# Will this change to a Trainium2 kernel pass its check?

The kernel runs 3 model parts in a row (loftr, citri, dsdec) on the 8 cores of one Trainium2 chip. It is written with Tile and Bass and kept as a source tree under src/, which a build step joins into one file. The check builds it, runs it in the instruction-level simulator with the race detector on, and compares the outputs with a reference. The source before the change passes.

## The change

~~~diff
--- a/src/citri/out.py
+++ b/src/citri/out.py
@@ -7,9 +7,6 @@
     nc.scalar.wait_ge(k.pe, n.pe + 1)
     nc.scalar.copy(a.y1r[:], a.bf(6)).then_inc(mark, 1)
     return n._replace(pe=n.pe + 1)
-def stored(k, every, out):
-    own = [(out[96:212, :], k.a.y1r[0:116, :]), (out[0:12, :], k.a.y1r[116:128, :])]
-    return own + [(out[first:last, :], every[first:last, :]) for first, last in ((12, 96), (212, 300), (300, 1024))]
 def places(k, every):
     return [[(every[96 + 116 * r:212 + 116 * r, :], k.a.y1r[0:116, :]), (every[12 * r:12 * r + 12, :], k.a.y1r[116:128, :])] for r in range(8)]
 
--- a/src/common/kernel.py
+++ b/src/common/kernel.py
@@ -7,7 +7,7 @@
 RING = 8
 SMALL = "gains taps citri dsdec edge x0 x1 loftr keys values issued latent bdown"
 SECTIONS = "state dense pair gate attend project mlp final"
-MARKS = "begun norm3 state gate kvs qs mixs os hid3 pair y0 y0r y1r h3 parts rows1 y1 out0 out1 out2 out3"
+MARKS = "begun keep0 keep1 norm3 state gate kvs qs mixs os hid3 pair y0 y0r y1r h3 parts rows1 y1 out0 out1 out2 out3"
 ROWS = "y0 y1 fs"
 class Kernel:
     def __init__(self, tc, ins, outs):
@@ -19,7 +19,7 @@
         self.ring = [tc.alloc_semaphore(f"ring{i}") for i in range(RING)]
         self.go = tc.alloc_semaphore("go")
         self.small, self.fin, self.mark = sems("small", SMALL), sems("fin", SECTIONS), sems("mark", MARKS)
-        self.far, self.sent = sems("far", ROWS, fresh=True), sems("sent", ROWS + " pair")
+        self.far, self.sent, self.own = sems("far", ROWS, fresh=True), sems("sent", ROWS + " pair"), sems("own", "y0 y1")
         self.pair = sems("pair", "credit h3 parts", fresh=True)
         self.y0 = tc.nc.dram_tensor("y0_every", [1280, 512], BF)
         self.y1 = tc.nc.dram_tensor("y1_every", [1024, 1024], BF)
--- a/src/common/rows.py
+++ b/src/common/rows.py
@@ -14,17 +14,20 @@
             arm_sends(k, arm, *one)
         for sem, count in ends if arm.logical % 8 else ():
             k.nc.gpsimd.wait_ge(sem, engines(arm) * count)
-def landed(k, every, far, count, mark):
+def keep(k, places, own, ready):
+    k.nc.sync.wait_ge(*ready)
+    for dst, src in places[0]:
+        k.nc.sync.dma_start(out=dst, in_=src).then_inc(own, 16)
+def landed(k, every, far, count, own, mark):
     sp = k.nc.sync
     sp.clobber_nop([sp.lower_ap(every[:, :])])
-    sp.wait_ge(far, arrivals(count))
+    for sem, value in ((far, arrivals(count)), own):
+        sp.wait_ge(sem, value)
     sp.nop().then_inc(mark, 1)
-def store(k, pieces, send=None):
-    first = k.nc.sync.partition_id() == 0
-    for out, src in pieces:
-        store = k.nc.sync.dma_start(out=out, in_=src, cond=first, max_dma_last_dim=512)
-        if send:
-            order = mybir.DependencyInfo(mybir.DependencyClass.Sync, mybir.DependencyReason.DATA)
-            k.tc.add_manual_dep(store.ins, send.ins.name, order, reason="behind the send")
+def store(k, every, out, send=None):
+    store = k.nc.sync.dma_start(out=out, in_=every, cond=k.nc.sync.partition_id() == 0, max_dma_last_dim=512)
+    if send:
+        order = mybir.DependencyInfo(mybir.DependencyClass.Sync, mybir.DependencyReason.DATA)
+        k.tc.add_manual_dep(store.ins, send.ins.name, order, reason="behind the send")
     k.tc.no_sync_barrier()
 
--- a/src/loftr/out.py
+++ b/src/loftr/out.py
@@ -14,9 +14,6 @@
         k.nc.scalar.wait_ge(k.pe, pe - 1 + min(i, 1))
         k.nc.scalar.copy(k.a.y0r[row:row + m, min(i, 1), :], k.a.bf(bank)[:m, at:at + 512]).then_inc(k.act, 1)
     return n._replace(act=n.act + len(pieces))
-def stored(k, every, out):
-    own = [(out[first:first + n, :], k.a.y0r[row:row + n, t, :]) for first, n, row, t in ((96, 116, 0, 0), (0, 12, 32, 1), (1024, 32, 0, 1))]
-    return own + [(out[first:last, :], every[first:last, :]) for first, last in ((12, 96), (1056, 1280), (212, 600), (600, 1024))]
 def places(k, every):
     return [[(every[96 + 116 * r:212 + 116 * r, :], k.a.y0r[0:116, 0, :]), (every[12 * r:12 * r + 12, :], k.a.y0r[32:44, 1, :]),
                (every[1024 + 32 * r:1056 + 32 * r, :], k.a.y0r[0:32, 1, :])] for r in range(8)]
--- a/src/schedule.py
+++ b/src/schedule.py
@@ -132,6 +132,7 @@
         consts.warm(k, 6, 10)
         n = cache.latents(k, n, 3, ((4, 0, 0), (5, 7, 0), (4, 0, 1)))
         n = out2.turn(k, n, g.dve, k.mark.y1r)
+        consts.warm(k, 1, 14)
         close(k, n, "gate")
     return n
 def fourth(k, n):
@@ -153,6 +154,7 @@
         n = b = weights.bias(k, n, 0)
         n = e = weights.powers(k, n, 0, b.dve)
         n = v = scores.past(k, n, 1, range(5))
+        consts.warm(k, 7, 16)
         n = f = weights.factors(k, n, 0, e.act)
         n = c = weights.turn(k, n, 0, f.dve)
         n = weights.maximum(k, n, 1, v.pe)
@@ -165,6 +167,7 @@
         n = c = weights.turn(k, n, 1, f.dve)
         n = context.context(k, n, 0, (2, 3), ())
         n = context.context(k, n, 1, range(4), ((k.dve, c.dve),))
+        consts.warm(k, 7, 6)
         n = context.copies(k, n, n.pe)
         n = context.mix(k, n, k.mark.mixs)
         consts.warm(k, 3, 24)
@@ -178,14 +181,18 @@
     n, *two = second(k, n)
     pair.norm(k, lambda arm: rows.arm_sends(k, arm, out.places(k, k.y0), k.far.y0, k.sent.y0, ((k.mark.y0r, 1),)), k.y0[:, :], a.y0r[:])
     stream.release(k)
+    with solo(k, "keep0", k.y0[:, :], a.y0r[:]):
+        rows.keep(k, out.places(k, k.y0), k.own.y0, (k.mark.y0r, 1))
+        k.nc.sync.nop().then_inc(k.mark.keep0, 1)
+    k.tc.no_sync_barrier()
     n = half(k, n, *two)
     gate.gather(k)
     stream.release(k)
     pair.parts(k, n)
     n = third(k, n)
     with solo(k, "y0", k.y0[:, :]):
-        rows.landed(k, k.y0, k.far.y0, 3, k.mark.y0)
-    rows.store(k, out.stored(k, k.y0, k.outs[0]))
+        rows.landed(k, k.y0, k.far.y0, 3, (k.own.y0, 48), k.mark.y0)
+    rows.store(k, k.y0[:, :], k.outs[0][:, :])
     query3.scatter(k)
     stream.release(k)
     with solo(k, "rows1", k.y1[:, :], a.y1r[:]):
@@ -193,6 +200,10 @@
         k.nc.gpsimd.nop().then_inc(k.mark.rows1, 1)
     k.tc.no_sync_barrier()
     n = fourth(k, n)
+    with solo(k, "keep1", k.y1[:, :], a.y1r[:]):
+        rows.keep(k, out2.places(k, k.y1), k.own.y1, (k.mark.y1r, 1))
+        k.nc.sync.nop().then_inc(k.mark.keep1, 1)
+    k.tc.no_sync_barrier()
     oproj3.gather_mix(k)
     with section(k, "project", "34", plan3.PROJECT, ("os", 1, "os")):
         n = oproj3.oproj(k, n, k.mark.os)
@@ -208,11 +219,10 @@
         consts.warm(k, 6, 24)
         close(k, n, "mlp")
     with solo(k, "y1", k.y1[:, :]):
-        rows.landed(k, k.y1, k.far.y1, 2, k.mark.y1)
-    *early, late = out2.stored(k, k.y1, k.outs[1])
-    rows.store(k, early)
+        rows.landed(k, k.y1, k.far.y1, 2, (k.own.y1, 32), k.mark.y1)
+    rows.store(k, k.y1[0:300, :], k.outs[1][0:300, :])
     sent = mlp3.gather_hidden(k)
-    rows.store(k, [late], sent)
+    rows.store(k, k.y1[300:1024, :], k.outs[1][300:1024, :], sent)
     with section(k, "final", "01234", plan3.FINAL, *((f"out{q}", 1, f"y2r{q}") for q in range(4))):
         n = d = down3.down(k, n)
         final.send(k, d)
~~~

## Review

The change moves each core's own rows into y0_every and y1_every through new keep sections. How do lines 1 to 80 of src/schedule.py order the sections?

~~~text
$ cat -n src/schedule.py | sed -n '1,80p'
1	from src.citri import conv, down, gate, pair, up
2	from src.citri import load as load2
3	from src.citri import norm as norm2
4	from src.citri import out as out2
5	from src.citri import plan as plan2
6	from src.common import consts, rows, stream
7	from src.common.kernel import START
8	from src.common.sections import close, section, solo
9	from src.dsdec import cache, context, final, latent, scores, vectors, weights
10	from src.dsdec import down as down3
11	from src.dsdec import load as load3
12	from src.dsdec import mlp as mlp3
13	from src.dsdec import oproj as oproj3
14	from src.dsdec import plan as plan3
15	from src.dsdec import query as query3
16	from src.loftr import kv, load, mlp, norm, oproj, out, query, state
17	from src.loftr import plan as plan1
18	def first(k):
19	    with section(k, "state", "01234567", plan1.STATE, ("state", 4, "ssend")):
20	        load.start(k)
21	        n = consts.fixed(k, START)
22	        k.nc.tensor.wait_ge(k.dve, 1)
23	        consts.warm(k, 3, 60)
24	        n, ready = norm.run(k, n)
25	        n = p = kv.project(k, n, ready)
26	        consts.warm(k, 5, 12)
27	        n = kv.counts(k, n)
28	        n = kv.activate(k, n, p.pe)
29	        n = kv.state(k, n, k.mark.state)
30	        n = query.project(k, n)
31	        n = load2.taps(k, n)
32	        n = load2.columns(k, n)
33	        n = load.columns(k, n)
34	        n = consts.means(k, n)
35	        n = state.blank(k, n)
36	        close(k, n, "state")
37	    return n
38	def between(k, b, bank):
39	    before = []
40	    def wait(n):
41	        before.append(n.pe)
42	        return cache.turned(k, n, b, (bank,))
43	    return wait, lambda n: cache.copied(k, n, b, (bank,), before[0], alone=True)
44	def second(k, n):
45	    a = k.a
46	    with section(k, "dense", "4567", plan1.DENSE + plan2.DENSE, ("begun", 1, "h3 y0r"), ("norm3", 1, "wup", "0123")):
47	        stream.behind(k, 1)
48	        n = vectors.columns(k, n)
49	        n = mlp.bias(k, n)
50	        n = norm2.bias(k, n)
51	        n = conv.diagonals(k, n, range(8))
52	        n = down.begin(k, n)
53	        stream.run(k, plan1.WMUP, [*load.weights(k, "w_mup", "w_mdown"), load3.cache(k, 0)])
54	        consts.warm(k, 5, 38)
55	        n = state.total(k, n)
56	        n = query.mix(k, n)
57	        n = o = oproj.run(k, n)
58	        n = mlp.norm(k, n, *between(k, 0, (3, 4, 0, 0)))
59	        n = mlp.up(k, n)
60	        n = vectors.turn(k, n)
61	        n = mlp.down(k, n)
62	        stream.run(k, plan2.WUP, load2.second(k, o.pe))
63	        stream.run(k, plan3.WUK, [load3.keys(k), *(load3.cache(k, b) for b in range(1, 3)), load3.queries(k)])
64	        down.bias(k)
65	        n, ready = conv.edges(k, n)
66	        n = conv.run(k, n, ready)
67	        c = n.pe
68	        n = vectors.blank(k, n)
69	        k.nc.gpsimd.nop().then_inc(k.mark.begun, 1)
70	        pe, one, two = [], ((4, 6, n.act + 5, 0),), []
71	        def fill(i, n):
72	            pe.append(n.pe)
73	            if i == 0:
74	                return out.copy(k, out.turn(k, n), n.pe + 2, (0,))
75	            if i == 1:
76	                return cache.turned(k, n, 1, one)
77	            if i == 2:
78	                n = cache.copied(k, n, 1, one, pe[1], alone=True)
79	                two.append((7, 4, 0, n.dve))
80	                return n
~~~

Lines 1 to 80 show the sections "state" and "dense" and the begun mark, but not the surroundings of keep0 and keep1. What do lines 81 to 160 of src/schedule.py run in the gate?

~~~text
$ cat -n src/schedule.py | sed -n '81,160p'
81	            k.nc.scalar.wait_ge(k.act, n.act)
82	            k.nc.scalar.nop().then_inc(k.mark.norm3, 1)
83	            k.nc.scalar.preload_act_table_set("gelu_apprx_tanh_and_others")
84	            return out.copy(k, cache.turned(k, n, 2, two), pe[0] + 2, (1, 2))
85	        n = norm2.run(k, n, c, fill)
86	        k.nc.vector.wait_ge(k.dve, n.dve)
87	        k.nc.vector.nop().then_inc(k.mark.h3, 1)
88	        k.nc.scalar.wait_ge(k.act, n.act)
89	        k.nc.scalar.nop().then_inc(k.mark.y0r, 1)
90	        close(k, n, "dense")
91	    k.tc.no_sync_barrier()
92	    return n, pe[3], two
93	def half(k, n, pe, two):
94	    with section(k, "pair", "01237", plan2.PAIR, ("gate", 3, "e2s psend", "45")):
95	        n = vectors.pad(k, n, k.a.wgate)
96	        dve = n.dve
97	        n = cache.copied(k, n, 2, two, pe)
98	        n = up.run(k, n, True, dve)
99	        n = vectors.gains(k, n, k.a.wq3, 0, 384, stream.landed(k, plan3.WQ))
100	        before = n.act
101	        stream.behind(k, 2)
102	        stream.run(k, plan3.LAT[3], [load3.cache(k, 3), load3.cache(k, 4), load3.rotary(k), load2.excite(k)])
103	        load3.latent(k)
104	        n = up.run(k, n, False, free=[before - 3 + b for b in range(4)], between=down.rows(k, n, before))
105	        n = n._replace(pe=n.pe + 1)
106	        n = gate.sums(k, n, k.mark.gate)
107	        m, act = n, n.act
108	        n = down.partial(k, n, range(1), act)
109	        n = gate.squeeze(k, n, k.mark.gate)
110	        n = vectors.gains(k, n, k.a.wkv, 0, 72, (k.small.latent, 16))
111	        n = down.partial(k, n, range(1, 8), act)
112	        close(k, n, "pair")
113	    return n
114	def third(k, n):
115	    a = k.a
116	    with section(k, "gate", "01234567", plan3.GATE, ("kvs", 1, "kvs"), ("qs", 2, "qs y1r")):
117	        stream.behind(k, 3)
118	        stream.run(k, plan3.LAT[5], load3.third(k))
119	        n = down.own(k, n, range(5))
120	        t = cache.turn_keys(k, n, 5)
121	        n = gate.excite(k, t, lambda n: cache.copy_keys(k, n, 5, t.pe))
122	        n = w = down.own(k, n, range(5, 8))
123	        n = gate.forward(k, n)
124	        n = q = query3.project(k, n)
125	        n = h = down.scaled(k, n, w.pe)
126	        query3.latents(k, n, q.pe, q.act, k.mark.kvs)
127	        n = down.received(k, n)
128	        n = query3.absorb(k, n, q, k.mark.qs)
129	        k.nc.tensor.wait_ge(k.mark.qs, 2)
130	        n = cache.rotary(k, n, (1, 2, 3))
131	        n = g = down.gated(k, n, h.act)
132	        consts.warm(k, 6, 10)
133	        n = cache.latents(k, n, 3, ((4, 0, 0), (5, 7, 0), (4, 0, 1)))
134	        n = out2.turn(k, n, g.dve, k.mark.y1r)
135	        close(k, n, "gate")
136	    return n
137	def fourth(k, n):
138	    with section(k, "attend", "01234567", plan3.ATTEND, ("mixs", 1, "mixs")):
139	        stream.behind(k, 4)
140	        stream.run(k, plan3.WUV + 3, load3.fourth(k))
141	        t = latent.turn(k, n)
142	        n = p = scores.pack(k, t)
143	        n = final.blank(k, n)
144	        n = vectors.pad(k, n, k.a.wupg)
145	        n = g = latent.gains(k, n, t.pe)
146	        k.nc.tensor.wait_ge(k.act, p.act)
147	        k.nc.tensor.wait_ge(k.dve, p.dve)
148	        n = scores.past(k, n, 0, range(2))
149	        n = key = latent.sums(k, n)
150	        n = u = scores.past(k, n, 0, range(2, 5))
151	        n = weights.maximum(k, n, 0, u.pe)
152	        n = scores.new(k, n, key.dve)
153	        n = b = weights.bias(k, n, 0)
154	        n = e = weights.powers(k, n, 0, b.dve)
155	        n = v = scores.past(k, n, 1, range(5))
156	        n = f = weights.factors(k, n, 0, e.act)
157	        n = c = weights.turn(k, n, 0, f.dve)
158	        n = weights.maximum(k, n, 1, v.pe)
159	        n = b = weights.bias(k, n, 1)
160	        n = x = latent.back(k, n, key.dve)
~~~

The surroundings of keep0 and keep1 are still not shown. What order do lines 161 to 240 of src/schedule.py give the pair, gate, landing, store and final steps?

~~~text
$ cat -n src/schedule.py | sed -n '161,240p'
161	        consts.warm(k, 7, 8)
162	        n = e = weights.powers(k, n, 1, b.dve)
163	        n = context.context(k, n, 0, (0, 1), ((k.act, c.act), (k.dve, x.dve)))
164	        n = f = weights.factors(k, n, 1, e.act)
165	        n = c = weights.turn(k, n, 1, f.dve)
166	        n = context.context(k, n, 0, (2, 3), ())
167	        n = context.context(k, n, 1, range(4), ((k.dve, c.dve),))
168	        n = context.copies(k, n, n.pe)
169	        n = context.mix(k, n, k.mark.mixs)
170	        consts.warm(k, 3, 24)
171	        close(k, n, "attend")
172	    return n
173	def run(k):
174	    a = k.a
175	    n = first(k)
176	    state.gather(k)
177	    stream.release(k)
178	    n, *two = second(k, n)
179	    pair.norm(k, lambda arm: rows.arm_sends(k, arm, out.places(k, k.y0), k.far.y0, k.sent.y0, ((k.mark.y0r, 1),)), k.y0[:, :], a.y0r[:])
180	    stream.release(k)
181	    n = half(k, n, *two)
182	    gate.gather(k)
183	    stream.release(k)
184	    pair.parts(k, n)
185	    n = third(k, n)
186	    with solo(k, "y0", k.y0[:, :]):
187	        rows.landed(k, k.y0, k.far.y0, 3, k.mark.y0)
188	    rows.store(k, out.stored(k, k.y0, k.outs[0]))
189	    query3.scatter(k)
190	    stream.release(k)
191	    with solo(k, "rows1", k.y1[:, :], a.y1r[:]):
192	        rows.send(k, (out2.places(k, k.y1), k.far.y1, k.sent.y1, ((k.mark.y1r, 1),)))
193	        k.nc.gpsimd.nop().then_inc(k.mark.rows1, 1)
194	    k.tc.no_sync_barrier()
195	    n = fourth(k, n)
196	    oproj3.gather_mix(k)
197	    with section(k, "project", "34", plan3.PROJECT, ("os", 1, "os")):
198	        n = oproj3.oproj(k, n, k.mark.os)
199	        consts.warm(k, 3, 32)
200	        close(k, n, "project")
201	    oproj3.gather_o(k)
202	    stream.release(k)
203	    with section(k, "mlp", "2356", plan3.MLP, ("hid3", 1, "hid3")):
204	        stream.behind(k, 5)
205	        stream.run(k, plan3.WDOWN, load3.sixth(k))
206	        n = mlp3.norm(k, n)
207	        n = mlp3.gate(k, n, k.mark.hid3)
208	        consts.warm(k, 6, 24)
209	        close(k, n, "mlp")
210	    with solo(k, "y1", k.y1[:, :]):
211	        rows.landed(k, k.y1, k.far.y1, 2, k.mark.y1)
212	    *early, late = out2.stored(k, k.y1, k.outs[1])
213	    rows.store(k, early)
214	    sent = mlp3.gather_hidden(k)
215	    rows.store(k, [late], sent)
216	    with section(k, "final", "01234", plan3.FINAL, *((f"out{q}", 1, f"y2r{q}") for q in range(4))):
217	        n = d = down3.down(k, n)
218	        final.send(k, d)
219	        k.nc.gpsimd.wait_ge(k.sent.pair, 48)
220	        consts.warm(k, 1, 30)
221	        n = final.total(k, n)
222	        close(k, n, "final")
223	    for q in range(4):
224	        k.nc.scalar.dma_start(out=k.outs[2][:, q * 512:q * 512 + 512], in_=k.a.y2r[q][:])
~~~

Lines 1 to 80 show that section and solo come from src/common/sections.py, but not what they do. How do section, solo and close order the engines, the tiles and the marks?

~~~text
$ cat -n src/common/sections.py | sed -n '1,80p'
1	CLOSERS = 4
2	def section(k, name, banks, names, *ready):
3	    done = {(getattr(k.fin, name), CLOSERS): k.a.pick(names, banks)} | {(getattr(k.mark, m), value): k.a.pick(*what) for m, value, *what in ready}
4	    return k.tc.tile_critical(name=name, done=done)
5	def solo(k, mark, *tensors):
6	    return k.tc.tile_critical(name=mark, done={(getattr(k.mark, mark), 1): list(tensors)})
7	def close(k, n, name):
8	    for engine, sem, count in ((k.nc.tensor, k.pe, n.pe), (k.nc.scalar, k.act, n.act), (k.nc.vector, k.dve, n.dve), (k.nc.gpsimd, k.pool, n.pool)):
9	        engine.wait_ge(sem, count)
10	        engine.nop().then_inc(getattr(k.fin, name), 1)
~~~

These files show the order: keep0 lands between the sends of pair.norm and the section "pair", keep1 after "attend", and the done marks of solo free y0r and y1r. On which engine do run, behind and release of src/common/stream.py issue and wait, and what would keep0 and keep1 hold up there?

~~~text
$ cat -n src/common/stream.py | sed -n '1,60p'
1	from src.common.kernel import RING
2	def run(k, first, loads):
3	    sp = k.nc.sync
4	    for i, (out, src, credits) in enumerate(loads, first):
5	        if i >= RING:
6	            sp.wait_ge(k.ring[i % RING], 16 * (i // RING))
7	        for sem, value in credits:
8	            sp.wait_ge(sem, value)
9	        sp.dma_start(out=out, in_=src).then_inc(k.ring[i % RING], 16)
10	def landed(k, i):
11	    return k.ring[i % RING], 16 * (i // RING + 1)
12	def wait(engine, k, i):
13	    engine.wait_ge(*landed(k, i))
14	def release(k):
15	    k.tc.no_sync_barrier()
16	    k.nc.gpsimd.nop().then_inc(k.go, 1)
17	    k.tc.no_sync_barrier()
18	def behind(k, i):
19	    k.nc.sync.wait_ge(k.go, i)
~~~

Lines 2 to 19 put loads and the go waits on nc.sync and the release on gpsimd, so keep0 and keep1 stand in the order of the loads on nc.sync. They mark the issue of DMAs, so landed must carry the wait. The three added warm-ups remain: which banks do rotary, latents and the turned keys of src/dsdec/cache.py use, and which engine copies each bank out under which wait?

~~~text
$ cat -n src/dsdec/cache.py | sed -n '1,70p'
1	from src.common import stream
2	from src.dsdec.plan import LAT, ROT, WUK
3	from src.common import transposes
4	def turn_keys(k, n, bank):
5	    stream.wait(k.nc.tensor, k, WUK)
6	    transposes.turn(k, bank, ((k.a.wuk[:, c, h, :], h * 512 + c * 128) for h in range(2) for c in range(4))).then_inc(k.pe, 1)
7	    return n._replace(pe=n.pe + 1)
8	def copy_keys(k, n, bank, pe):
9	    k.nc.vector.wait_ge(k.pe, pe)
10	    k.nc.vector.tensor_copy(k.a.wukT[:].rearrange("p h c -> p (h c)"), k.a.bf(bank)).then_inc(k.dve, 1)
11	    return n._replace(dve=n.dve + 1)
12	def turned(k, n, first, banks):
13	    for i, (*pair, act, dve) in enumerate(banks):
14	        for h in range(2):
15	            k.nc.tensor.wait_ge(*((k.dve, dve) if h else (k.act, act)))
16	            if h == 0:
17	                stream.wait(k.nc.tensor, k, LAT[first + i])
18	            cols = [slice(128 * (2 * h + c), 128 * (2 * h + c) + 128) for c in range(2)]
19	            transposes.turn(k, pair[h], ((k.a.lat[first + i][:, j, cols[c]], c * 512 + j * 128) for c in range(2) for j in range(4))).then_inc(k.pe, 1)
20	    return n._replace(pe=n.pe + 2 * len(banks))
21	def copied(k, n, first, banks, pe, alone=False):
22	    nc = k.nc
23	    act, dve = (nc.scalar, nc.scalar.copy, k.act), (nc.vector, nc.vector.tensor_copy, k.dve)
24	    for i, (*pair, _, _) in enumerate(banks):
25	        for h, (engine, copy, sem) in enumerate((dve if alone else act, dve)):
26	            engine.wait_ge(k.pe, pe + 2 * i + h + 1)
27	            copy(k.a.latT[first + i][:, 2 * h:2 * h + 2, :].rearrange("p c s -> p (c s)"), k.a.bf(pair[h])).then_inc(sem, 1)
28	    m = len(banks)
29	    return n._replace(act=n.act + (0 if alone else m), dve=n.dve + (2 * m if alone else m))
30	def latents(k, n, first, banks):
31	    banks = [(x, y, n.act + left, n.dve + left) for x, y, left in banks]
32	    return copied(k, turned(k, n, first, banks), first, banks, n.pe)
33	def rotary(k, n, banks):
34	    nc, a = k.nc, k.a
35	    stream.wait(nc.tensor, k, ROT)
36	    for i in range(3):
37	        bank = a.bf(banks[i])
38	        transposes.turn(k, banks[i], ((a.rot[:, 2 * i + b, j, :], b * 512 + j * 128) for b in range(2) for j in range(4))).then_inc(k.pe, 1)
39	        engine, copy, sem = ((nc.scalar, nc.scalar.copy, k.act) if i == 1 else (nc.vector, nc.vector.tensor_copy, k.dve))
40	        engine.wait_ge(k.pe, n.pe + i + 1)
41	        copy(a.rotT[:, 2 * i:2 * i + 2, :].rearrange("p b s -> p (b s)"), bank[0:64, :]).then_inc(sem, 1)
42	    return n._replace(pe=n.pe + 3, act=n.act + 1, dve=n.dve + 2)
~~~

What waits or increments, if any, surround the matmuls of warm at lines 15 to 50 of src/common/consts.py?

~~~text
$ cat -n src/common/consts.py | sed -n '15,50p'
15	    nc.gpsimd.wait_ge(k.pool, n.pool + 1)
16	    nc.gpsimd.affine_select(out=a.ident[:], in_=a.ident[:], compare_op=OP.not_equal, fill=1.0, base=0, pattern=[[-1, 128]], channel_multiplier=1).then_inc(k.pool, 1)
17	    return n._replace(dve=n.dve + 8, pool=n.pool + 2)
18	def means(k, n):
19	    for t, v in ((k.a.ones10[:], 1 / 1024), (k.a.ones11[:], 1 / 2048)):
20	        k.nc.vector.memset(t, v).then_inc(k.dve, 1)
21	    return n._replace(dve=n.dve + 2)
22	def warm(k, bank, count):
23	    for i in range(count):
24	        k.nc.tensor.matmul(k.a.f32(bank)[:, 0:128], k.a.ones5[:], k.a.ones5[:], start=True, stop=True)
25	def edges(k, engine, pid):
26	    table = np.ones((8, 128, 4), np.float32)
27	    own = np.zeros(256, np.float32)
28	    for first, count, before, after in ROWS:
29	        own[first + before:first + count - after] = 1
30	    table[:, :, 0], table[:, :, 1] = own[:128], own[128:]
31	    table[0, :, 2] = 0
32	    table[7, :, 3] = 0
33	    masks = k.nc.inline_tensor(table, name="masks")
34	    engine.dma_start(out=k.a.edge[:], in_=masks[bass.ds(pid, 1), :, :].rearrange("o p f -> (o p) f")).then_inc(k.small.edge, 16)
35	def rows(engine, sem, tile, vectors):
36	    at = 0
37	    for v in vectors:
38	        flat = v.rearrange("(r c) -> r c", c=128) if len(v.shape) == 1 else v.rearrange("j (b c) -> (j b) c", c=128)
39	        engine.dma_start(out=tile[at:at + flat.shape[0], :], in_=flat).then_inc(sem, 16)
40	        at += flat.shape[0]
41	def turn(k, n, rows, count, bank, out):
42	    nc, a = k.nc, k.a
43	    transposes.turn(k, bank, ((rows[0:count, :], 0),)).then_inc(k.pe, 1)
44	    nc.scalar.wait_ge(k.pe, n.pe + 1)
45	    nc.scalar.activation(out=out, in_=a.bf(bank)[:, 0:count], func=AF.Copy).then_inc(k.act, 1)
46	    return n._replace(pe=n.pe + 1, act=n.act + 1)
~~~

The attend section decides the two warm-ups in bank 7. Which banks do pack, past and new of src/dsdec/scores.py write, and under which waits?

~~~text
$ cat -n src/dsdec/scores.py | sed -n '1,60p'
1	from src.common.gemm import product
2	from src.common.ops import AX, OP
3	BANKS, NEW = (4, 6), 5
4	def pack(k, n):
5	    for h, (copy, sem) in enumerate(((k.nc.vector.tensor_copy, k.dve), (k.nc.scalar.copy, k.act))):
6	        src = k.a.qall[:].rearrange("p r (c h) b -> p h c b r", h=2)[:, h]
7	        copy(k.a.qpad[:].rearrange("p c b (r h) -> p h c b r", h=2)[:, h, :, :, 0:8], src).then_inc(sem, 1)
8	    return n._replace(act=n.act + 1, dve=n.dve + 1)
9	def span(k, t):
10	    return k.a.f32(BANKS[t])[0:96, :]
11	def new_span(k, t):
12	    return k.a.snew[:, t:t + 1]
13	def past(k, n, t, parts):
14	    nc, a = k.nc, k.a
15	    for c in parts:
16	        for i in range(3):
17	            b, p = 3 * t + i, 128 if c < 4 else 64
18	            keys = a.latT[b][:, c, :] if c < 4 else a.rotT[:, b, :]
19	            ins = nc.tensor.matmul(span(k, t)[32 * i:32 * i + 32], a.qpad[0:p, c, b, :], keys, start=c == 0, stop=c == 4)
20	    if parts[-1] == 4:
21	        ins.then_inc(k.pe, 1)
22	        n = n._replace(pe=n.pe + 1)
23	    return n
24	def new(k, n, keys):
25	    nc, a = k.nc, k.a
26	    nc.tensor.wait_ge(k.dve, keys)
27	    for t in range(2):
28	        s = slice(3 * t, 3 * t + 3)
29	        pieces = [(a.qpad[0:p, c, s, :].rearrange("p b r -> p (b r)"), a.newT[0:p, c, s]) for c, p in enumerate((128, 128, 128, 128, 64))]
30	        ins = product(k, a.f32(NEW)[0:96, s], pieces)
31	    ins.then_inc(k.pe, 1)
32	    nc.vector.wait_ge(k.pe, n.pe + 1)
33	    own = a.whose[:, 0, 0:3].unsqueeze(1).broadcast_to([96, 2, 3])
34	    nc.vector.tensor_tensor(a.sown[:], a.f32(NEW)[0:96, 0:6].rearrange("p (t i) -> p t i", t=2), own, OP.mult).then_inc(k.dve, 1)
35	    nc.vector.wait_ge(k.dve, n.dve + 1)
36	    nc.vector.tensor_reduce(a.snew[:], a.sown[:], AX.X, OP.add).then_inc(k.dve, 1)
37	    return n._replace(pe=n.pe + 1, dve=n.dve + 2)
~~~

Which banks do maximum, bias, powers, factors and turn of src/dsdec/weights.py read and write, and when?

~~~text
$ cat -n src/dsdec/weights.py | sed -n '1,70p'
1	from src.common import softmax
2	from src.dsdec.config import SCALE
3	from src.dsdec.scores import span
4	def maximum(k, n, t, pe):
5	    return softmax.maximum(k, n, span(k, t), k.a.smx[:, t, :], pe)
6	def bias(k, n, t):
7	    return softmax.bias(k, n, k.a.snew[:, t:t + 1], k.a.smx[:, t, :], SCALE)
8	def powers(k, n, t, dve):
9	    return softmax.powers(k, n, span(k, t), k.a.P[:, t, :], k.a.snew[:, t:t + 1], k.a.smx[:, t, :], SCALE, dve)
10	def factors(k, n, t, act):
11	    a = k.a
12	    return softmax.factors(k, n, a.smx[:, t, :], act, (a.dg[:, t, :], a.ident[0:96, 0:96]), (a.pn[:, t, :], a.whose[:, t, :]))
13	def turn(k, n, t, dve):
14	    nc, a = k.nc, k.a
15	    bank = a.f32(2 + t)
16	    nc.tensor.wait_ge(k.dve, dve)
17	    for j in range(4):
18	        nc.tensor.matmul(bank[:, j * 96:j * 96 + 96], a.P[:, t, j * 128:j * 128 + 128], a.dg[:, t, :], start=True, stop=True)
19	    nc.tensor.matmul(bank[0:6, 384:480], a.pn[:, t, :], a.ident[0:96, 0:96], start=True, stop=True).then_inc(k.pe, 1)
20	    engine, copy, sem = ((nc.scalar, nc.scalar.copy, k.act), (nc.vector, nc.vector.tensor_copy, k.dve))[t]
21	    engine.wait_ge(k.pe, n.pe + 1)
22	    copy(a.PT[:, t].rearrange("p j c -> p (j c)"), bank[:, 0:384]).then_inc(sem, 1)
23	    copy(a.PTn[:, t, :], bank[0:6, 384:480]).then_inc(sem, 1)
24	    return n._replace(pe=n.pe + 1, **({"dve": n.dve + 2} if t else {"act": n.act + 2}))
~~~

The second added warm-up in bank 7 follows the call context.context(k, n, 1, range(4), ...). Which banks do context, copies and mix of src/dsdec/context.py use, and who reads them under which wait?

~~~text
$ cat -n src/dsdec/context.py | sed -n '1,60p'
1	from src.common import stream
2	from src.common.gemm import product
3	from src.dsdec.plan import WUV
4	def context(k, n, t, blocks, ready):
5	    nc, a = k.nc, k.a
6	    for sem, value in ready:
7	        nc.tensor.wait_ge(sem, value)
8	    for c in blocks:
9	        cols, at = slice(c * 128, c * 128 + 128), (c % 2) * 96 + t * 48
10	        bank = a.f32(c // 2)
11	        for i in range(3):
12	            for j in range(4):
13	                nc.tensor.matmul(bank[:, at + 16 * i:at + 16 * i + 16], a.lat[3 * t + i][:, j, cols], a.PT[:, t, j, 32 * i:32 * i + 16],
14	                                 start=t == 0 and c % 2 == 0 and i == 0 and j == 0, stop=False, skip_group_check=True)
15	        rows = a.PTn[:, t, :].rearrange("b (i h) -> b i h", i=3)[:, :, 0:16]
16	        ins = nc.tensor.matmul(bank[:, at:at + 48], a.latn[:, cols], rows, start=False, stop=True, skip_group_check=True)
17	        if t and c % 2:
18	            ins.then_inc(k.pe, 1)
19	            n = n._replace(pe=n.pe + 1)
20	    return n
21	def copies(k, n, pe):
22	    for h, (engine, copy, sem) in enumerate(((k.nc.scalar, k.nc.scalar.copy, k.act), (k.nc.vector, k.nc.vector.tensor_copy, k.dve))):
23	        engine.wait_ge(k.pe, pe - 1 + h)
24	        copy(k.a.ctxT[:, 2 * h:2 * h + 2, :].rearrange("p c n -> p (c n)"), k.a.f32(h)[:, 0:192]).then_inc(sem, 1)
25	    return n._replace(act=n.act + 1, dve=n.dve + 1)
26	def mix(k, n, mark):
27	    nc, a = k.nc, k.a
28	    for b in range(4):
29	        stream.wait(nc.tensor, k, WUV + b)
30	    nc.tensor.wait_ge(k.act, n.act)
31	    nc.tensor.wait_ge(k.dve, n.dve)
32	    for h in range(16):
33	        ins = product(k, a.f32(2)[:, h * 6:h * 6 + 6], ((a.wuv[c][:, h * 128:h * 128 + 128], a.ctxT[:, c, h:96:16]) for c in range(4)))
34	    ins.then_inc(k.pe, 1)
35	    nc.vector.wait_ge(k.pe, n.pe + 1)
36	    nc.vector.tensor_copy(a.mixs[:].rearrange("p h b -> p (h b)"), a.f32(2)[:, 0:96]).then_inc(mark, 1)
37	    return n._replace(pe=n.pe + 1)
~~~

The functions turn, gains, sums and back belong to the same section. Which banks do the functions of src/dsdec/latent.py use, and who reads them when?

~~~text
$ cat -n src/dsdec/latent.py | sed -n '1,70p'
1	from src.common.gemm import product
2	from src.common.ops import AF, OP, spread
3	from src.common import transposes
4	from src.dsdec.config import VEC
5	def turn(k, n):
6	    kv = k.a.kvall[:].rearrange("b r c -> b (r c)")
7	    transposes.turn(k, 0, ((kv[:, c * 128:min(c * 128 + 128, 576)], c * 6) for c in range(5))).then_inc(k.pe, 1)
8	    return n._replace(pe=n.pe + 1)
9	def gains(k, n, pe):
10	    nc, a = k.nc, k.a
11	    nc.scalar.wait_ge(k.pe, pe)
12	    nc.scalar.activation(out=a.lsq[:], in_=a.bf(0)[:, 0:24], func=AF.Square).then_inc(k.act, 1)
13	    nc.vector.wait_ge(k.act, n.act + 1)
14	    lat = a.bf(0)[:, 0:24].rearrange("p (c b) -> p c b", c=4)
15	    nc.vector.tensor_tensor(a.newg[:], lat, spread(a.vc3[:, VEC["g_c"]:VEC["g_c"] + 4], 2, 6), OP.mult).then_inc(k.dve, 1)
16	    nc.vector.tensor_copy(a.krt[:], a.bf(0)[0:64, 24:30]).then_inc(k.dve, 1)
17	    return n._replace(act=n.act + 1, dve=n.dve + 2)
18	def sums(k, n):
19	    nc, a = k.nc, k.a
20	    nc.tensor.wait_ge(k.act, n.act)
21	    product(k, a.f32(1)[:, 0:6], ((a.ones5[:], a.lsq[:, c * 6:c * 6 + 6]) for c in range(4))).then_inc(k.pe, 1)
22	    nc.tensor.wait_ge(k.dve, n.dve)
23	    nc.tensor.matmul(a.f32(2)[0:64, 0:6], a.turn[:], a.krt[:], start=True, stop=True).then_inc(k.pe, 1)
24	    nc.scalar.wait_ge(k.pe, n.pe + 1)
25	    nc.scalar.activation(out=a.lrs[:], in_=a.f32(1)[:, 0:6], func=AF.Ln, bias=a.eps[:, 1:2]).then_inc(k.act, 1)
26	    nc.scalar.wait_ge(k.act, n.act + 1)
27	    nc.scalar.activation(out=a.lrs[:], in_=a.lrs[:], func=AF.Exp, scale=-0.5).then_inc(k.act, 1)
28	    nc.vector.wait_ge(k.pe, n.pe + 2)
29	    nc.vector.tensor_copy(a.newT[0:64, 4, :], a.f32(2)[0:64, 0:6]).then_inc(k.dve, 1)
30	    nc.vector.wait_ge(k.act, n.act + 2)
31	    nc.vector.tensor_tensor(a.newT[:, 0:4, :], a.newg[:], spread(a.lrs[:], 1, 4), OP.mult).then_inc(k.dve, 1)
32	    return n._replace(pe=n.pe + 2, act=n.act + 2, dve=n.dve + 2)
33	def back(k, n, dve):
34	    k.nc.tensor.wait_ge(k.dve, dve)
35	    transposes.turn(k, 3, ((k.a.newT[:, c, :], c * 128) for c in range(4))).then_inc(k.pe, 1)
36	    k.nc.vector.wait_ge(k.pe, n.pe + 1)
37	    k.nc.vector.tensor_copy(k.a.latn[:], k.a.bf(3)[0:6, 0:512]).then_inc(k.dve, 1)
38	    return n._replace(pe=n.pe + 1, dve=n.dve + 1)
~~~

Line 24 of src/common/consts.py shows that warm overwrites columns 0 to 127 of its bank. src/dsdec/scores.py line 3, weights.py line 15, context.py lines 10 and 33 and latent.py lines 7 to 35 name banks 0 to 6, so attend leaves bank 7 to warm; cache.py line 41 copies bank 1 on nc.vector for rotary. Does pair.norm in src/citri/pair.py list k.y0 and y0r under a mark that nc.sync can reach before keep0?

~~~text
$ cat -n src/citri/pair.py | sed -n '1,50p'
1	from src.common import exchange
2	from src.common.sections import solo
3	HALF = 16
4	def norm(k, more, *tensors):
5	    with solo(k, "pair", k.a.h3[:], k.a.h3p[:], *tensors):
6	        exchange.to_partner(k, ((k.mark.h3, 1),), k.a.h3p[:], k.a.h3[:], k.pair.h3, k.pair.credit, more)
7	        k.nc.gpsimd.nop().then_inc(k.mark.pair, 1)
8	    k.tc.no_sync_barrier()
9	def parts(k, n):
10	    with solo(k, "parts", k.a.psend[:], k.a.precv[:]):
11	        exchange.to_partner(k, ((k.pair.credit, HALF), (k.act, n.act)), k.a.precv[:], k.a.psend[:], k.pair.parts)
12	        k.nc.gpsimd.nop().then_inc(k.mark.parts, 1)
13	    k.tc.no_sync_barrier()
~~~

Lines 4 to 8 list h3, h3p, y0 and y0r under the mark pair, which gpsimd increments after to_partner. No line that was read shows how the race detector treats the clobber, nor the semaphore limit. Which result does the changed kernel give?

## Verdict

1. Change: places[0] goes by DMA from y0r and y1r into y0_every and y1_every; the stores then read those tensors whole. Warm-ups are added in banks 1 and 7.
2. Before, the stores read y0r and y1r directly. Now keep waits for mark y0r or y1r, and landed waits for own at 48 (three DMAs of 16) or 32 (two).
3. Marks keep0 and keep1 show issue, not completion. Landed's own wait precedes marks y0 and y1, which guard the stores.
4. Rows are disjoint: rank 0 takes 0-12, 96-212 and 1024-1056 in places of src/loftr/out.py, and 0-12 and 96-212 in places of src/citri/out.py.
5. Queue: keep0 waits for mark y0r; pair.norm precedes go 2, which half's loads await anyway. keep1 follows attend's loads and waits for mark y1r, which needs no later nc.sync work. No cycle was found.
6. Bank 1: rotary's vector copy is covered by the k.dve wait in cache.py line 15 during latents. Bank 7: attend's scores, weights, context and latent lines name banks 0 to 6; gate's copies end before fin gate.
7. Open: the clobber in landed precedes the own wait. Remote arrivals were likewise unordered with it, so it likely counts as a declaration for Tile. The semaphore limit is unread. Both weigh little.

Forecast: passes.

## The check

~~~text
tile_stack_loftr_citri_dsdec.py: 49 modules, 1683 lines
Relative error of output 0 in the simulator: 2.717e-03
Relative error of output 1 in the simulator: 4.004e-03
Relative error of output 2 in the simulator: 4.572e-03
1 passed
~~~

## What the pass rests on

The changed kernel passed with relative errors of 2.717e-03, 4.004e-03 and 4.572e-03, which does not show how the clobber or the semaphore limit was treated. The wait for own in landed seems to carry most: what do lines in docs/trainium-docs/engines/05-dma-engines.md say on the order of two transfers from one engine?

~~~text
$ grep -rnE 'same (queue|ring|engine)|FIFO|in order|out of order|unordered|not ordered' docs/trainium-docs/engines/05-dma-engines.md
(library or docs, not printed)
~~~

src/ now holds the changed kernel: which exact lines of src/common/rows.py hold keep and landed, so that only the wait for own can be taken away?

~~~text
$ cat -n src/common/rows.py | sed -n '15,34p'
15	        for sem, count in ends if arm.logical % 8 else ():
16	            k.nc.gpsimd.wait_ge(sem, engines(arm) * count)
17	def keep(k, places, own, ready):
18	    k.nc.sync.wait_ge(*ready)
19	    for dst, src in places[0]:
20	        k.nc.sync.dma_start(out=dst, in_=src).then_inc(own, 16)
21	def landed(k, every, far, count, own, mark):
22	    sp = k.nc.sync
23	    sp.clobber_nop([sp.lower_ap(every[:, :])])
24	    for sem, value in ((far, arrivals(count)), own):
25	        sp.wait_ge(sem, value)
26	    sp.nop().then_inc(mark, 1)
27	def store(k, every, out, send=None):
28	    store = k.nc.sync.dma_start(out=out, in_=every, cond=k.nc.sync.partition_id() == 0, max_dma_last_dim=512)
29	    if send:
30	        order = mybir.DependencyInfo(mybir.DependencyClass.Sync, mybir.DependencyReason.DATA)
31	        k.tc.add_manual_dep(store.ins, send.ins.name, order, reason="behind the send")
32	    k.tc.no_sync_barrier()
~~~

Lines 423 to 427 and 520 of the DMA page said that one queue does not order a read behind an earlier transfer's write, and that the completion semaphore does; rows.py lines 24 and 25 hold the two waits. Does the check report a race on the stored rows once the wait for own is gone?

The wait for own on lines 24 and 25 of src/common/rows.py guards the reads of y0_every and y1_every by store against the writes that keep issues by DMA. The marks keep0 and keep1 rise when those DMAs have been issued, so Tile's wait for them does not show that the rows have landed. Without own, only far and the marks stand between the writes of core 0's own y1 rows and the store, and far counts other cores' sends. The race detector should report a RaceCondition between a DMA of keep and the conditional DMA of store on nc.sync.

~~~diff
--- a/src/common/rows.py
+++ b/src/common/rows.py
@@ -21,7 +21,7 @@
 def landed(k, every, far, count, own, mark):
     sp = k.nc.sync
     sp.clobber_nop([sp.lower_ap(every[:, :])])
-    for sem, value in ((far, arrivals(count)), own):
+    for sem, value in ((far, arrivals(count)),):
         sp.wait_ge(sem, value)
     sp.nop().then_inc(mark, 1)
 def store(k, every, out, send=None):
~~~

The build should succeed and the simulator should stop with a RaceCondition, likely on core 0, worker 1, between the keep DMA that writes y1_every and the store DMA on nc.sync that reads y1_every.

~~~text
tile_stack_loftr_citri_dsdec.py: 49 modules, 1683 lines
E   concourse.bass_interp.WorkerRaceCondition: Worker process crashed during simulation: 1 (exit code 1)
E   Worker 1 raised bass_rust.RaceCondition: Single-core race (core 0)
E   READ(y1_every) without proper synchronization with prior op WRITE(y1_every) that updates own_y1 to 16, but this READ only waited on own_y1 >= 0. Both are SDMA packets (numbered per (queue, engine) ring, over the whole run, in the order their producers registered them): prior is packets on HWDGE queue of SP (qSPDynamicHW) engines 0,1,2,3 (#57 on engine 0); current is packets on HWDGE queue of SP (qSPDynamicHW) engines 0,1,2,3,4,5,6,7,8,9,10,11,12,13,14,15 (#62 on engine 0): the two DMAs spray these bytes over their engines differently (or the simulator does not know which engine moves which byte of one of them, as for a DMA transpose, or for engines the software DGE chose from a cursor the simulator does not know): some byte both touch may ride one engine in the earlier DMA and another in the later, so no ring position is credited. Remedy: wait the earlier DMA's semaphore before issuing the later one.
E   Prior Instruction I-4729 :  SP DMACopy wait:S[mark_qs]>=2 out=[dt.bfloat16@y1_every_set+98304:[[1024, 116], [1, 1024]]] in=[dt.bfloat16@timed_kernel/y1r_193_set:[[1024, 116], [1, 1024]]] queue=qSPDynamicHW mode=Copy oob_is_err=True cce_op=AluOpType.bypass single_packet=False ant_dge_precooked=True  update:S[own_y1]+=16 layer=timed_kernel
E   Current Instruction I-5029 :  SP DMACopy wait:S[mark_keep1]>=1 out=[dt.bfloat16@out_1_set:R[SP_tmp_6568][[256, 1200], [1, 256]], R64[SP_bcreg1_lo:SP_bcreg1_hi]] in=[dt.bfloat16@y1_every_set:[[256, 1200], [1, 256]], R64[SP_bcreg1_lo:SP_bcreg1_hi]] queue=qSPDynamicHW mode=Copy oob_is_err=False cce_op=AluOpType.bypass single_packet=False ant_dge_precooked=False  update:S[DMAHW1_88]+=16 layer=timed_kernel
E   Prior WRITE AP: PhysicalAccessPattern(ap=[[1024, 116], [1, 1024]], offset=98304, dtype=dt.bfloat16, dynamic_ap_info=None, memref='y1_every', memsetref='y1_every_set', shape_register=None, bass_ap=None)
E   Current READ AP: PhysicalAccessPattern(ap=[[256, 1200], [1, 256]], offset=0, dtype=dt.bfloat16, dynamic_ap_info=None, memref='y1_every', memsetref='y1_every_set', shape_register=None, bass_ap=None)
E   Shadow view of prior WRITE:1545
E   Shadow view of current READ:1912
E   Prior Instruction Traceback:
E     File "test_sim_stack_loftr_citri_dsdec.py", line 1161, in test_tile_stack_loftr_citri_dsdec
E       _rtest()
E     File "test_sim_stack_loftr_citri_dsdec.py", line 867, in test_tile_stack_loftr_citri_dsdec
E       _ret = tile_stack_loftr_citri_dsdec_kernel(tc, ins, outs)
E     File "src/main.py:9, in tile_stack_loftr_citri_dsdec_kernel
E       schedule__run(common_kernel__Kernel(tc, ins, outs))
E     File "src/schedule.py:204, in schedule__run
E       common_rows__keep(k, citri_out__places(k, k.y1), k.own.y1, (k.mark.y1r, 1))
E     File "src/common/rows.py:20, in common_rows__keep
E       k.nc.sync.dma_start(out=dst, in_=src).then_inc(own, 16)
E   Current Instruction Traceback:
E     File "test_sim_stack_loftr_citri_dsdec.py", line 1161, in test_tile_stack_loftr_citri_dsdec
E       _rtest()
E     File "test_sim_stack_loftr_citri_dsdec.py", line 867, in test_tile_stack_loftr_citri_dsdec
E       _ret = tile_stack_loftr_citri_dsdec_kernel(tc, ins, outs)
E     File "src/main.py:9, in tile_stack_loftr_citri_dsdec_kernel
E       schedule__run(common_kernel__Kernel(tc, ins, outs))
E     File "src/schedule.py:223, in schedule__run
E       common_rows__store(k, k.y1[0:300, :], k.outs[1][0:300, :])
E     File "src/common/rows.py:28, in common_rows__store
E       store = k.nc.sync.dma_start(out=out, in_=every, cond=k.nc.sync.partition_id() == 0, max_dma_last_dim=512)
E   caused by RuntimeError: in instruction I-5029: OpDebugInfo(OpDebugInfoData { op_name: None, tensorizer_id: None, filename: Some("tile_stack_loftr_citri_dsdec.py"), lineno: Some(648), bass_funcname: Some("common_rows__store"), kernel_name: Some("test_tile_stack_loftr_citri_dsdec:timed_kernel"), 
1 failed
~~~

## Why

In src/common/rows.py, keep issues DMAs on nc.sync that write core 0's own rows into y0_every and y1_every. Marks keep0 and keep1 rise once these are issued; landed waits for own at 48 or 32 before it raises mark y0 or y1. This version passed. With both own waits removed, the run ended in a RaceCondition on core 0: the store at src/schedule.py line 223 waited for mark_keep1, yet read y1_every without proper synchronization with keep's write. That bears out the wait for y1_every; the runs do not isolate y0_every, the added warm-ups or the clobber.

In these runs, storing core 0's y1 rows from y1_every held with the own wait and failed without both own waits, while the source before the change stored them straight from y1r and passed.

Read before the verdict: src/schedule.py:1-80, src/schedule.py:81-160, src/schedule.py:161-240, src/common/sections.py:1-80, src/common/stream.py:1-60, src/dsdec/cache.py:1-70, src/common/consts.py:15-50, src/dsdec/scores.py:1-60, src/dsdec/weights.py:1-70, src/dsdec/context.py:1-60, src/dsdec/latent.py:1-70, src/citri/pair.py:1-50.
